# Will this change to a Trainium2 kernel pass its check?

The kernel runs 3 model parts in a row (starcoder3, gmlpb, pe) on the 8 cores of one Trainium2 chip. It is written with Tile and Bass and kept as a source tree under src/, which a build step joins into one file. The check builds it, runs it in the instruction-level simulator with the race detector on, and compares the outputs with a reference. The source before the change passes.

## The change

~~~diff
--- a/src/gmlpb/layer.py
+++ b/src/gmlpb/layer.py
@@ -68,5 +68,5 @@
         rows.collect(k, 0, "gm_x")
         block(k, 1, lambda: k.mem["gm_x"][:], meet, lambda: k.rest.send(meet, range(1, 3)))
         pe_layer.early_loads(k, "repeated", "gm_zr11")
-    return low
+    low.write()
 
--- a/src/pe/attend.py
+++ b/src/pe/attend.py
@@ -20,11 +20,11 @@
         bank=bank,
         last=head == HEADS - 1,
     )
-def run(k):
+def run(k, extra):
     m = k.mem
     weights, turned = Ring([f"pe_p{i}" for i in range(3)]), Ring([f"pe_pT{i}" for i in range(3)])
     att, banks = Attention(k, Ring(BANKS["scores"]), weights, turned, Ring(BANKS["turned"])), Ring(BANKS["beside"])
-    parts, scaled = Parts(k, banks), []
+    parts, scaled, work = Parts(k, banks), [], extra
     def project(t, j, mixed):
         cols = slice(512 * j, 512 * j + 512)
         pairs = [(m["pe_mix"][:, P * t : P * t + P], m["pe_wo"][:, 0, cols])]
@@ -33,7 +33,10 @@
         if i == 2:
             scaled.append(scale(k, 0))
         t, one = divmod(i - HEADS - 2, HEADS)
-        others = [lambda mixed: idle(k, (5, 4, 3)[min(i, 2)], banks)]
+        if i > HEADS * TILES + 2 - len(work):
+            others = [lambda mixed, one=work[i - HEADS * TILES - 3]: one(banks)]
+        else:
+            others = [lambda mixed: idle(k, (5, 4, 3)[min(i, 2)], banks)]
         return ([lambda mixed: project(t, one, mixed)] if 0 <= t < TILES else []) + others
     def mixed_out(t):
         return m["pe_mix"][:, P * t : P * t + P], k.bank(OUT)[:, 0:P]
--- a/src/pe/layer.py
+++ b/src/pe/layer.py
@@ -18,7 +18,7 @@
     k.stream.hold([behind])
     k.stream.send(what[name]())
 def late_loads(k):
-    k.stream.hold(["pe_h1"])
+    k.stream.hold(["sc_high_recv4"])
     k.stream.send([loads.weights(k, "down"), loads.weights(k, "up")])
 def send_parts(k, meet, pieces):
     for t, j in pieces:
@@ -26,7 +26,7 @@
 def gather(k, meet, name):
     for half in range(2):
         meet.gather_turned(k.mem[f"{name}{half}"][:], k.mem[f"{name}_own{half}"])
-def run(k, before):
+def run(k):
     m = k.mem
     y1 = Output(k, "y1", lambda t: m["gm_y"][16 * t : 16 * t + 16, :], 512, k.outs[1][:, :], range(4))
     quarters = [m[f"pe_out{q}"] for q in range(WIDTH // QUARTER)]
@@ -48,17 +48,15 @@
         k.rest.send(meet, range(3, 4))
         y1.send(meet)
         k.rest.fill("pe_h")
+        k.rest.send(meet, range(4, 5))
         late_loads(k)
         k.rest.sums(5)
-        for one in (*before, y1):
-            one.write()
+        high[0].send(meet)
+        y1.write()
         qkv.run(k)
         table(k, ACT.Exp)
-        k.rest.send(meet, range(4, 5))
-        high[0].send(meet)
-        attend.run(k)
+        attend.run(k, k.rest.pieces(5))
         send_parts(k, meet, [(t, j) for t in range(TILES) for j in range(COLS)])
-        k.rest.sums(5)
         late = [f"pe_recv{TILES - 1}{COLS - 1}"]
         k.sends.hold(late)
         for one in high[1:3]:
@@ -66,7 +64,7 @@
         k.stream.hold(late)
         for one in high[:2]:
             one.write()
-        warm(k, 10, "pe_parts")
+        warm(k, 8, "pe_parts")
         with section(k, "pe_mid"):
             sums, turns, spare = Ring([0, 1]), Ring([2, 3]), Ring([4])
             owned.collect_attention(k, sums)
@@ -80,7 +78,6 @@
         meet.phase_over()
         with section(k, "pe_scale"):
             owned.scale(k, 1)
-        k.sends.hold(["pe_h21"])
         for one in high[3:]:
             one.send(meet)
         owned.base(k, 1, lambda cols: m["pe_x4"][:, cols])
--- a/src/schedule.py
+++ b/src/schedule.py
@@ -25,6 +25,6 @@
     layer.queries(k)
     layer.attention(k)
     layer.mlp(k)
-    low = gm_layer.run(k)
-    pe_layer.run(k, [low])
+    gm_layer.run(k)
+    pe_layer.run(k)
 
--- a/src/starcoder3/down.py
+++ b/src/starcoder3/down.py
@@ -28,13 +28,17 @@
         k.pe.matmul(psum, picker(k, TILES - 1, ROWS), m[f"sc_low_recv{TILES - 1}"][:], start=True, stop=False)
         k.DVE.wait(k.PE.mark(k.pe.matmul(psum, w, m["sc_x1B"][:, 0:512], start=False, stop=True)))
         k.DVE.mark(k.dve.tensor_copy(m["sc_y0_last"][first:ROWS, :], psum[first:ROWS, :]))
-def high_rows(k, chunk, j, banks):
+def high_rows(k, chunk, j, banks, by_act=False):
     m, rows, cols, bank = k.mem, chunk.rows, slice(512 * j, 512 * j + 512), banks.take(k.PE)
     x1 = m[f"sc_x1{chunk.name}"]
     received = [m[f"sc_high_recv{t}"][:, 512 * (j - 1) : 512 * j] for t in chunk.tiles]
-    psum, summed = add_parts(k, bank, received, rows, [])
-    k.DVE.wait(summed)
-    point = k.DVE.mark(k.dve.tensor_tensor(x1[:, cols], psum, x1[:, cols], OP.add))
+    psum, summed = add_parts(k, bank, received, rows, [(m["ident"][0:rows, 0:rows], x1[:, cols])] if by_act else [])
+    if by_act:
+        k.ACT.wait(summed)
+        point = k.ACT.mark(k.act.copy(x1[:, cols], psum))
+    else:
+        k.DVE.wait(summed)
+        point = k.DVE.mark(k.dve.tensor_tensor(x1[:, cols], psum, x1[:, cols], OP.add))
     banks.free(point)
     return point
 assert COLS == 6
--- a/src/starcoder3/rest.py
+++ b/src/starcoder3/rest.py
@@ -36,6 +36,11 @@
                 down.high_rows(k, (A, B)[i // PIECES], 1 + i % PIECES, banks)
             banks.over(k)
         self.summed = steps.stop
+    def pieces(self, n):
+        steps = range(self.summed, self.summed + n)
+        self.summed = steps.stop
+        args = [((A, B)[i // PIECES], 1 + i % PIECES) for i in steps]
+        return [lambda banks, one=one: down.high_rows(self.k, *one, banks, by_act=True) for one in args]
     def output(self, tiles):
         k = self.k
         chunk = A if tiles.start < B.first else B
~~~

## Review

The change moves the attention-time sums of the high rows into pe/attend.py, moves two sends, turns a stream hold to another buffer, and writes the low output earlier. In which order do the sends, holds and sums of src/pe/layer.py stand around the moved lines?

~~~text
$ cat -n src/pe/layer.py | sed -n '1,80p'
1	from src.common.exchange import meeting
2	from src.common.kern import ACT
3	from src.common.order import Ring, section
4	from src.common.parts import Parts
5	from src.common.root import LastOutput, Output
6	from src.common.setup import idle, table, warm
7	from src.gmlpb import rows
8	from src.pe import attend, enter, loads, mlp, owned, qkv
9	from src.pe.config import COLS, QUARTER, TILES, WIDTH
10	def early_loads(k, name, behind):
11	    repeated = [("pe_scales", ("ls_a", "ls_m")), ("pe_bias", ("b_o", "b_down"))]
12	    what = {
13	        "tables": lambda: [loads.tables(k)],
14	        "qkv": lambda: [loads.w_qkv(k)],
15	        "o": lambda: [loads.weights(k, "o")],
16	        "repeated": lambda: [loads.repeated(k, *one) for one in repeated],
17	    }
18	    k.stream.hold([behind])
19	    k.stream.send(what[name]())
20	def late_loads(k):
21	    k.stream.hold(["pe_h1"])
22	    k.stream.send([loads.weights(k, "down"), loads.weights(k, "up")])
23	def send_parts(k, meet, pieces):
24	    for t, j in pieces:
25	        meet.scatter_rows((k.mem[f"pe_recv{t}{j}"][:], k.mem[f"pe_part{t}{j}"][:]))
26	def gather(k, meet, name):
27	    for half in range(2):
28	        meet.gather_turned(k.mem[f"{name}{half}"][:], k.mem[f"{name}_own{half}"])
29	def run(k, before):
30	    m = k.mem
31	    y1 = Output(k, "y1", lambda t: m["gm_y"][16 * t : 16 * t + 16, :], 512, k.outs[1][:, :], range(4))
32	    quarters = [m[f"pe_out{q}"] for q in range(WIDTH // QUARTER)]
33	    y2 = LastOutput(k, quarters, lambda t, cols: m[f"pe_y{cols.start // QUARTER}"][16 * t : 16 * t + 16, :], k.outs[2], range(TILES))
34	    recv = [m[f"pe_recv{t}{j}"][:] for t in range(TILES) for j in range(COLS)]
35	    high = [k.rest.output(range(t, t + 1)) for t in range(5)]
36	    roots = [one.all[:] for one in (y1, *high)] + [one[:] for one in quarters]
37	    outs = [m[f"pe_h{i}"][:] for i in range(2)] + recv + [m[f"pe_h2{i}"][:] for i in range(2)] + roots
38	    outs += k.rest.buffers(range(3, 5))
39	    n = len(outs) + len(quarters)
40	    rows.collect(k, 1, "gm_y")
41	    with meeting(k, outs, n=n, phases=2, roots=len(roots)) as meet:
42	        k.rest.fill("pe_norm")
43	        enter.stats(k)
44	        enter.norm(k)
45	        gather(k, meet, "pe_h")
46	        owned.base(k, 0, lambda cols: m["gm_y"][0:48, :])
47	        k.sends.hold(["pe_h1"])
48	        k.rest.send(meet, range(3, 4))
49	        y1.send(meet)
50	        k.rest.fill("pe_h")
51	        late_loads(k)
52	        k.rest.sums(5)
53	        for one in (*before, y1):
54	            one.write()
55	        qkv.run(k)
56	        table(k, ACT.Exp)
57	        k.rest.send(meet, range(4, 5))
58	        high[0].send(meet)
59	        attend.run(k)
60	        send_parts(k, meet, [(t, j) for t in range(TILES) for j in range(COLS)])
61	        k.rest.sums(5)
62	        late = [f"pe_recv{TILES - 1}{COLS - 1}"]
63	        k.sends.hold(late)
64	        for one in high[1:3]:
65	            one.send(meet)
66	        k.stream.hold(late)
67	        for one in high[:2]:
68	            one.write()
69	        warm(k, 10, "pe_parts")
70	        with section(k, "pe_mid"):
71	            sums, turns, spare = Ring([0, 1]), Ring([2, 3]), Ring([4])
72	            owned.collect_attention(k, sums)
73	            idle(k, 8, spare)
74	            owned.norm(k, turns)
75	            sums.over(k)
76	            turns.over(k)
77	            spare.over(k)
78	        table(k, ACT.Gelu_apprx_tanh)
79	        gather(k, meet, "pe_h2")
80	        meet.phase_over()
~~~

The listing shows the order: fill, late_loads, sums(5), writes, qkv, send of rest 4, high[0].send, attend.run, sums(5). What does the whole of src/starcoder3/rest.py set for sums, send, output, fill and buffers, and which counters does it keep?

~~~text
$ cat -n src/starcoder3/rest.py | sed -n '1,80p'
1	from src.common.arena import BANKS
2	from src.common.order import Ring, section
3	from src.common.parts import Parts
4	from src.common.root import Output
5	from src.starcoder3 import down
6	from src.starcoder3.config import A, B, COLS, TILES
7	PIECES = COLS - 1
8	ORDER = [(1, 1), *((0, j) for j in range(1, COLS)), *((1, j) for j in range(2, COLS))]
9	ORDER += [(t, j) for t in B.tiles for j in range(1, COLS)]
10	class Rest:
11	    def __init__(self, k, gaps):
12	        self.k, self.gaps, self.made, self.sent, self.summed, self.turn = k, gaps, 0, 0, 0, 0
13	    def fill(self, gap):
14	        k, groups = self.k, range(self.made, min(self.made + self.gaps[gap], PIECES * TILES))
15	        if not groups:
16	            return
17	        self.turn += 1
18	        with section(k, f"sc_rest{self.turn}"):
19	            parts = Parts(k, Ring(BANKS["rest"]), ("act",))
20	            for g in groups:
21	                down.group(k, parts, *ORDER[g])
22	            parts.banks.over(k)
23	        self.made = groups.stop
24	    def buffers(self, tiles):
25	        return [self.k.mem[f"sc_high_recv{t}"][:] for t in tiles]
26	    def send(self, meet, tiles):
27	        assert not any(t in tiles for t, _ in ORDER[self.made :])
28	        down.send(self.k, meet, "high", tiles)
29	        self.sent = tiles.stop
30	    def sums(self, n):
31	        k, steps = self.k, range(self.summed, self.summed + n)
32	        assert self.sent >= (A.n if steps.stop <= PIECES else TILES)
33	        with section(k, f"sc_sums{self.summed}"):
34	            banks = Ring(BANKS["rest"])
35	            for i in steps:
36	                down.high_rows(k, (A, B)[i // PIECES], 1 + i % PIECES, banks)
37	            banks.over(k)
38	        self.summed = steps.stop
39	    def output(self, tiles):
40	        k = self.k
41	        chunk = A if tiles.start < B.first else B
42	        def rows(t):
43	            first = 16 * (t - chunk.first)
44	            return k.mem[f"sc_x1{chunk.name}"][first : first + 16, 512:]
45	        out = k.outs[0][128 * tiles.start : 128 * tiles.stop, 512:]
46	        return Output(k, f"y0_high{tiles.start}", rows, 512 * PIECES, out, tiles)
~~~

rest.py shows sums advancing a counter with an assertion on sent. How do high_rows and send in src/starcoder3/down.py order their reads, and do they wait for received rows or for a writer of sc_x1?

~~~text
$ cat -n src/starcoder3/down.py | sed -n '1,80p'
1	from src.common.collect import add_parts, picker, shifted
2	from src.common.kern import OP
3	from src.common.order import section
4	from src.starcoder3.config import A, B, CHUNKS, COLS, P, ROWS, TILES, UP_BLOCKS
5	def group(k, parts, t, j):
6	    m, chunk = k.mem, A if t < B.first else B
7	    at = P * (t - chunk.first)
8	    pairs = [(m[f"sc_hid{chunk.name}{b}"][:, at : at + P], m[f"sc_wd{j}"][:, b, :]) for b in range(UP_BLOCKS)]
9	    if j == 0:
10	        parts.group(f"sc_low_part{t}", m[f"sc_low_part{t}"][:], pairs)
11	    else:
12	        parts.group(f"sc_high_part{t}", m[f"sc_high_part{t}"][:, 512 * (j - 1) : 512 * j], pairs)
13	def send(k, meet, which, tiles):
14	    pairs = [(k.mem[f"sc_{which}_recv{t}"][:], k.mem[f"sc_{which}_part{t}"][:]) for t in tiles]
15	    for some in [[pair] for pair in pairs] if which == "low" else [pairs]:
16	        meet.scatter_rows(*some)
17	def low_rows(k, bank):
18	    m, cols, rows = k.mem, slice(0, 512), 16 * (TILES - 1)
19	    received = [m[f"sc_low_recv{t}"][:] for t in range(TILES - 1)]
20	    residual = [(shifted(k, c.rows, 16 * c.first, rows), m[f"sc_x1{c.name}"][:, cols]) for c in CHUNKS]
21	    psum, summed = add_parts(k, bank, received, rows, residual)
22	    k.DVE.wait(summed)
23	    return k.DVE.mark(k.dve.tensor_copy(m["sc_y0"][:], psum))
24	def last_low_rows(k, bank):
25	    m, first = k.mem, 16 * (TILES - 1)
26	    with section(k, "sc_low_last"):
27	        psum, w = k.bank(bank)[0:ROWS, :], shifted(k, B.rows, 16 * B.first, ROWS)
28	        k.pe.matmul(psum, picker(k, TILES - 1, ROWS), m[f"sc_low_recv{TILES - 1}"][:], start=True, stop=False)
29	        k.DVE.wait(k.PE.mark(k.pe.matmul(psum, w, m["sc_x1B"][:, 0:512], start=False, stop=True)))
30	        k.DVE.mark(k.dve.tensor_copy(m["sc_y0_last"][first:ROWS, :], psum[first:ROWS, :]))
31	def high_rows(k, chunk, j, banks):
32	    m, rows, cols, bank = k.mem, chunk.rows, slice(512 * j, 512 * j + 512), banks.take(k.PE)
33	    x1 = m[f"sc_x1{chunk.name}"]
34	    received = [m[f"sc_high_recv{t}"][:, 512 * (j - 1) : 512 * j] for t in chunk.tiles]
35	    psum, summed = add_parts(k, bank, received, rows, [])
36	    k.DVE.wait(summed)
37	    point = k.DVE.mark(k.dve.tensor_tensor(x1[:, cols], psum, x1[:, cols], OP.add))
38	    banks.free(point)
39	    return point
40	assert COLS == 6
~~~

down.py shows high_rows taking a bank with banks.take(k.PE) and making DVE wait on its summed point; the matmul with ident is new in the by_act form. What does src/pe/attend.py do with idle, banks and the steps numbered i?

~~~text
$ cat -n src/pe/attend.py | sed -n '1,80p'
1	from src.common.arena import BANKS
2	from src.common.attention import Attention, Tile
3	from src.common.order import Ring
4	from src.common.parts import Parts
5	from src.common.setup import idle
6	from src.common.weave import run as run_woven
7	from src.common.weave import weave
8	from src.pe.config import COLS, DIM, HEADS, P, TILES, TOKENS
9	from src.pe.owned import scale
10	OUT = BANKS["mixed"]
11	def query_tile(k, t, head):
12	    m, dims, bank = k.mem, slice(DIM * head, DIM * head + DIM), OUT
13	    return Tile(
14	        query=lambda: m["pe_q"][dims, P * t : P * t + P],
15	        keys=lambda: m["pe_k"][dims, :],
16	        masks=[],
17	        value=lambda j: m["pe_v"][:, j, dims],
18	        n=TILES,
19	        out=lambda: k.bank(bank)[dims, 0:P],
20	        bank=bank,
21	        last=head == HEADS - 1,
22	    )
23	def run(k):
24	    m = k.mem
25	    weights, turned = Ring([f"pe_p{i}" for i in range(3)]), Ring([f"pe_pT{i}" for i in range(3)])
26	    att, banks = Attention(k, Ring(BANKS["scores"]), weights, turned, Ring(BANKS["turned"])), Ring(BANKS["beside"])
27	    parts, scaled = Parts(k, banks), []
28	    def project(t, j, mixed):
29	        cols = slice(512 * j, 512 * j + 512)
30	        pairs = [(m["pe_mix"][:, P * t : P * t + P], m["pe_wo"][:, 0, cols])]
31	        parts.group(f"pe_part{t}{j}", m[f"pe_part{t}{j}"][:], pairs, [[mixed[t], scaled]])
32	    def pieces(i):
33	        if i == 2:
34	            scaled.append(scale(k, 0))
35	        t, one = divmod(i - HEADS - 2, HEADS)
36	        others = [lambda mixed: idle(k, (5, 4, 3)[min(i, 2)], banks)]
37	        return ([lambda mixed: project(t, one, mixed)] if 0 <= t < TILES else []) + others
38	    def mixed_out(t):
39	        return m["pe_mix"][:, P * t : P * t + P], k.bank(OUT)[:, 0:P]
40	    def everything():
41	        steps = [query_tile(k, t, head) for t in range(TILES) for head in range(HEADS)]
42	        mixed = yield from weave(k, att, steps, HEADS, mixed_out, pieces)
43	        for i in range(len(steps) + 2, HEADS * (TILES + 1) + 2):
44	            for piece in pieces(i):
45	                piece(mixed)
46	        yield
47	    run_woven(k, "pe_att", att, banks, HEADS * TILES + 3, everything(), "pe_mix")
48	    assert COLS == HEADS and TOKENS == P * TILES
~~~

attend.py indexes work by i - HEADS*TILES - 3, which turns from -1 to 0 if i reaches HEADS*TILES + 3, and line 43 runs i to HEADS*(TILES+1)+1. What are HEADS and TILES in src/pe/config.py, so that the highest i can be found?

~~~text
$ cat -n src/pe/config.py | sed -n '1,60p'
1	P = 128
2	TOKENS, WIDTH, HIDDEN, CORES = 384, 1024, 4096, 8
3	KT, TILES = WIDTH // P, TOKENS // P
4	HALF = KT // 2
5	ROWS = 16 * TILES
6	HEADS, DIM = 2, 64
7	SCALE = 0.125
8	UP_BLOCKS = HIDDEN // CORES // P
9	COLS = WIDTH // 512
10	QUARTER = WIDTH // 4
~~~

Config gives HEADS 2, TILES 3, so HEADS*TILES is 6: the test in attend.py is i > 3 with five pieces, i = 4 gives index -5, and i = 9 gives index 0. Does weave call pieces for each i from 0 to 7, and does the woven runner call any piece twice?

~~~text
$ grep -rnE '.*' src/common/weave.py
1:from src.common.order import section
2:def weave(k, att, steps, heads, mixed_out, pieces, act_turns=lambda i: i % 3 == 2):
3:    mixed, n = {}, len(steps)
4:    for i in range(n + 2):
5:        work = list(pieces(i))
6:        for following in ([steps[0]] if i == 0 else []) + steps[i + 1 : i + 2]:
7:            att.begin(following)
8:        if i < n:
9:            att.middle(steps[i])
10:        for piece in work[: len(work) // 2]:
11:            piece(mixed)
12:        if 0 < i <= n:
13:            att.turn(steps[i - 1], act_turns(i))
14:        for piece in work[len(work) // 2 :]:
15:            piece(mixed)
16:        if i > 1:
17:            before = steps[i - 2]
18:            done = att.product(before)
19:            if before.last:
20:                u = (i - 2) // heads
21:                out, psum = mixed_out(u)
22:                k.ACT.wait(done)
23:                mixed[u] = att.out_credit[before.bank] = k.ACT.mark(k.act.copy(out, psum))
24:        yield i
25:    return mixed
26:def run(k, name, att, banks, iterations, it, mix, before=None, after=None):
27:    with section(k, name):
28:        if before:
29:            before()
30:        for _ in range(iterations):
31:            next(it)
32:        att.over(mix)
33:        banks.over(k)
34:        if after:
35:            after()
~~~

Weave calls pieces for i from 0 to 7 and attend.py adds 8 and 9, so the six values 4 to 9 meet indices -5 to -1 and then 0; piece 0 likely runs twice. What does src/common/order.py do in section, Ring.take, Ring.free and Ring.over?

~~~text
$ grep -rnE '.*' src/common/order.py
1:from contextlib import contextmanager
2:class Line:
3:    def __init__(self, k, engine, name):
4:        self.k, self.engine, self.count = k, engine, 0
5:        self.sem = k.tc.alloc_semaphore(name)
6:    def mark(self, instruction):
7:        instruction.then_inc(self.sem, 1)
8:        self.count += 1
9:        return self, self.count, self.k.section_id
10:    def wait(self, *points):
11:        for point in points:
12:            if isinstance(point, list):
13:                self.wait(*point)
14:            elif point and point[2] == self.k.section_id:
15:                self.engine.wait_ge(point[0].sem, point[1])
16:    def wait_own(self):
17:        self.engine.wait_ge(self.sem, self.count)
18:class Ring:
19:    def __init__(self, buffers):
20:        self.buffers, self.credit, self.turn, self.at = list(buffers), [None] * len(buffers), 0, 0
21:    def take(self, writer):
22:        self.at = self.turn % len(self.buffers)
23:        self.turn += 1
24:        writer.wait(self.credit[self.at])
25:        return self.buffers[self.at]
26:    def free(self, points, at=None):
27:        self.credit[self.at if at is None else at] = points
28:    def over(self, k):
29:        for name, points in zip(self.buffers, self.credit):
30:            if points:
31:                k.over(points, name)
32:@contextmanager
33:def section(k, name):
34:    k.section_id += 1
35:    for line in k.lines:
36:        line.count = 0
37:    k.touched, k.listed, k.users, done = {}, {}, {}, {}
38:    with k.tc.tile_critical(name=name, done=done):
39:        yield
40:        unnamed = set(k.users) - {tensor[:].tensor.name for tensor in k.touched.values()}
(49 lines in all)
~~~

A section resets the line counts and opens a tile_critical; wait skips points of an older section_id. What do add_parts and picker in src/common/collect.py do with residual pairs, and do their matmuls wait for an earlier ACT write of x1?

~~~text
$ grep -rnE '.*' src/common/collect.py
1:def picker(k, t, rows):
2:    return k.mem["pick"][:, 128 - 16 * t : 128 - 16 * t + rows]
3:def shifted(k, count, shift, rows):
4:    return k.mem["wide"][0:count, 128 - shift : 128 - shift + rows]
5:def add_parts(k, bank, received, rows, extra, between=lambda i: None):
6:    psum = k.bank(bank)[0:rows, 0 : received[0].shape[-1]]
7:    pairs = [(picker(k, t, rows), part) for t, part in enumerate(received)] + extra
8:    for i, (w, m) in enumerate(pairs):
9:        between(i)
10:        last = k.pe.matmul(psum, w, m, start=i == 0, stop=i == len(pairs) - 1)
11:    return psum, k.PE.mark(last)
~~~

add_parts accumulates residual pairs as extra matmuls into one bank and itself makes no wait on an earlier writer of x1. Where else is ident used, and what are the BANKS?

~~~text
$ grep -rnE '"ident"|"wide"|"pick"|"(beside|rest|mixed|scores|turned)"|BANKS =|gaps|Rest\(|\.fill\(|rest\.(send|sums)|low\.(send|write)|def (idle|scale)\b' src
src/starcoder3/layer.py:66:        parts = Parts(k, Ring(BANKS["rest"]), ("act",))
src/starcoder3/layer.py:115:        k.rest.fill("upB")
src/starcoder3/layer.py:125:        k.rest.fill("low0")
src/starcoder3/layer.py:129:        k.rest.fill("low1")
src/starcoder3/kv.py:9:        which = m["ident"][0:4, 0:4].unsqueeze(2).to_broadcast([4, 4, ROWS])
src/starcoder3/kv.py:22:        view, turned = flip(k, TURNED, [m["sc_v_own"][:, g, :] for g in range(2)], m["ident"][:], P)
src/starcoder3/q.py:45:                att.out_credit[BANKS["mixed"]] = point
src/starcoder3/rest.py:11:    def __init__(self, k, gaps):
src/starcoder3/rest.py:12:        self.k, self.gaps, self.made, self.sent, self.summed, self.turn = k, gaps, 0, 0, 0, 0
src/starcoder3/rest.py:14:        k, groups = self.k, range(self.made, min(self.made + self.gaps[gap], PIECES * TILES))
src/starcoder3/rest.py:19:            parts = Parts(k, Ring(BANKS["rest"]), ("act",))
src/starcoder3/rest.py:34:            banks = Ring(BANKS["rest"])
src/starcoder3/attend.py:8:OUT = BANKS["mixed"]
src/starcoder3/attend.py:32:        self.att, self.over = Attention(k, Ring(BANKS["scores"]), weights, turned, Ring(BANKS["turned"])), queries.over
src/starcoder3/attend.py:33:        self.banks = Ring(BANKS["beside"])
src/starcoder3/ln1.py:26:    return flip(k, BANKS["first_norm"][g], [block(n, j) for j in range(PIECE)], m["ident"][:], 16 * TILES)
src/starcoder3/ln1.py:37:        view, turned = flip(k, 5, [raw[:, j, :] for j in range(PIECE)], k.mem["ident"][:], 4 * PIECES)
src/starcoder3/ln1.py:55:                    turned = k.pe.transpose(view[64 * half : 64 * half + 64, j, :], block, m["ident"][:])
src/starcoder3/residual.py:22:def scale(k, chunk, g):
src/pe/owned.py:16:def scale(k, which):
src/pe/layer.py:42:        k.rest.fill("pe_norm")
src/pe/layer.py:48:        k.rest.send(meet, range(3, 4))
src/pe/layer.py:50:        k.rest.fill("pe_h")
src/pe/layer.py:52:        k.rest.sums(5)
src/pe/layer.py:57:        k.rest.send(meet, range(4, 5))
src/pe/layer.py:61:        k.rest.sums(5)
src/pe/enter.py:30:            view, turned = flip(k, 6 + i, [wide[:, t, :] for t in range(TILES)], m["ident"][:], P)
src/pe/attend.py:10:OUT = BANKS["mixed"]
src/pe/attend.py:26:    att, banks = Attention(k, Ring(BANKS["scores"]), weights, turned, Ring(BANKS["turned"])), Ring(BANKS["beside"])
src/pe/qkv.py:41:        view, turned = flip(k, 5, [value[:, P * i : P * i + P] for i in range(TILES)], m["ident"][:], P)
src/schedule.py:22:    k.rest = Rest(k, GAPS)
src/common/flip.py:24:    view, turned = flip(k, bank, [block(b) for b in blocks], k.mem["ident"][:], rows)
src/common/arena.py:5:BANKS = {
src/common/arena.py:6:    "scores": (0, 1),
src/common/arena.py:7:    "turned": (2, 3),
src/common/arena.py:8:    "mixed": 4,
src/common/arena.py:9:    "beside": (5, 6, 7),
src/common/arena.py:17:    "rest": (6, 7),
src/common/setup.py:6:NAMES = (("ident", 128), ("ones", 128), ("causal", 128), ("window", 128), ("half_turn", 128), ("pair_turn", 128), ("wide", 256), ("pick", 256))
src/common/setup.py:22:        consts.identity(k, k.mem["ident"][:])
(59 lines in all)
~~~

beside is banks 5, 6 and 7, apart from scores, turned and mixed. In src/common/parts.py, does Parts.group make PE wait for the mixed point that ACT marks in weave, so that a second run of piece 0 at i = 9 follows its first ACT write?

~~~text
$ grep -rnE '.*' src/common/parts.py
1:class Parts:
2:    def __init__(self, k, banks, engines=("act", "dve")):
3:        self.k, self.banks, self.turn, self.last = k, banks, 0, {}
4:        self.evacuate_by(engines)
5:    def evacuate_by(self, engines):
6:        k = self.k
7:        lines = {"act": (k.ACT, k.act.copy), "dve": (k.DVE, k.dve.tensor_copy)}
8:        self.engines = [lines[name] for name in engines]
9:    def group(self, name, out, pairs, ready=None):
10:        k = self.k
11:        bank = self.banks.take(k.PE)
12:        each = ready if isinstance(ready, list) else [ready] + [None] * len(pairs)
13:        psum = k.bank(bank)[0 : out.shape[0], 0 : out.shape[1]]
14:        for i, (w, m) in enumerate(pairs):
15:            k.PE.wait(each[i])
16:            product = k.pe.matmul(psum, w, m, start=i == 0, stop=i == len(pairs) - 1)
17:        product = k.PE.mark(product)
18:        line, copy = self.engines[self.turn % len(self.engines)]
19:        self.turn += 1
20:        line.wait(product)
21:        done = line.mark(copy(out, psum))
22:        self.banks.free(done)
23:        self.last.setdefault(name, {})[line] = done
24:        k.over([point for point in self.last[name].values() if point[2] == k.section_id], name)
25:        return done
~~~

Parts.group makes PE wait on ready, in which project passes mixed[t] and scaled; mixed[2] is marked by ACT at i = 7, after the ACT copy of i = 4, so a rerun at i = 9 is ordered. Is every fill of rest in src/ before the moved send of tile 4, and where is GAPS counted to 25 pieces?

~~~text
$ grep -rnE 'rest\.fill\(|GAPS|fill\(f?"|rest\.(send|sums|output|pieces|buffers)\(|"pe_h"' src
src/starcoder3/layer.py:115:        k.rest.fill("upB")
src/starcoder3/layer.py:125:        k.rest.fill("low0")
src/starcoder3/layer.py:129:        k.rest.fill("low1")
src/pe/layer.py:35:    high = [k.rest.output(range(t, t + 1)) for t in range(5)]
src/pe/layer.py:38:    outs += k.rest.buffers(range(3, 5))
src/pe/layer.py:42:        k.rest.fill("pe_norm")
src/pe/layer.py:45:        gather(k, meet, "pe_h")
src/pe/layer.py:48:        k.rest.send(meet, range(3, 4))
src/pe/layer.py:50:        k.rest.fill("pe_h")
src/pe/layer.py:52:        k.rest.sums(5)
src/pe/layer.py:57:        k.rest.send(meet, range(4, 5))
src/pe/layer.py:61:        k.rest.sums(5)
src/schedule.py:19:GAPS = {"upB": 1, "low0": 1, "low1": 1, "gm_norm": 2, "gm_h": 3, "gm_stats00": 1, "gm_stats01": 1, "gm_stats1": 2}
src/schedule.py:20:GAPS |= {"gm_parts0": 2, "gm_parts1": 2, "pe_norm": 2, "pe_h": 2}
src/schedule.py:22:    k.rest = Rest(k, GAPS)
src/gmlpb/layer.py:27:    k.rest.fill("gm_norm")
src/gmlpb/layer.py:35:    k.rest.fill("gm_h")
src/gmlpb/layer.py:48:        k.rest.fill("gm_stats1")
src/gmlpb/layer.py:52:            k.rest.fill(f"gm_stats0{half}")
src/gmlpb/layer.py:56:    k.rest.fill(f"gm_parts{b}")
src/gmlpb/layer.py:59:        k.rest.send(meet, range(1))
src/gmlpb/layer.py:63:    outs = buffers(k, 0) + buffers(k, 1) + [k.mem[f"sc_low_recv{TILES}"][:]] + k.rest.buffers(range(3)) + [low.all[:]]
src/gmlpb/layer.py:69:        block(k, 1, lambda: k.mem["gm_x"][:], meet, lambda: k.rest.send(meet, range(1, 3)))
~~~

The gaps total 1+1+1+2+2+3+3+1+1+2+2+2+2+2 = 25 groups, all of them before the moved send of tile 4, so the assertion in send holds. Which tiles and rows do chunks A and B have in src/starcoder3/config.py, and so which output rows would a twice-run piece 0 alter?

~~~text
$ grep -rnE '.*' src/starcoder3/config.py
1:P = 128
2:TOKENS, WIDTH, HIDDEN, CORES = 640, 3072, 6144, 8
3:HEADS, DIM = 3, 128
4:SCALE = 0.088388348
5:KT = WIDTH // P
6:TILES, WINDOW_TILES = 5, 4
7:UP_BLOCKS = HIDDEN // CORES // P
8:PIECE = 6
9:PIECES = KT // PIECE
10:COLS = WIDTH // 512
11:ROWS = 16 * TILES
12:class Chunk:
13:    def __init__(self, name, first, n):
14:        self.name, self.first, self.n = name, first, n
15:        self.size, self.rows = P * n, 16 * n
16:        self.tiles = range(first, first + n)
17:        self.cols = slice(P * first, P * first + self.size)
18:        self.at = slice(first, first + n)
19:A, B = Chunk("A", 0, 2), Chunk("B", 2, 3)
20:CHUNKS = (A, B)
21:def piece(rows, g):
22:    return rows[:, P * PIECE * g : P * PIECE * (g + 1)]
23:def block(rows, j):
24:    return rows.rearrange("r (p j) -> r j p", j=PIECE)[:, j, :]
~~~

Chunk B is tiles 2, 3 and 4 with 48 rows, so piece 0 is columns 512 to 1023 of sc_x1B. The index at i = 9 weighs most.

## Verdict

1. The change puts five sums for chunk B inside pe_att, with sc_x1B added on PE through ident and the result copied by ACT; it sends tile 4 and high[0] earlier, turns the stream hold of late_loads from pe_h1 to sc_high_recv4 and drops a hold on k.sends.
2. Before, rest.sums(5) ran each of the steps 5 to 9 once.
3. Now weave.py runs i = 0 to 7 and attend.py line 43 adds 8 and 9 (HEADS 2, TILES 3). The test is i > 6 + 2 - 5 = 3, and the index is i - 9: i = 4 to 8 give -5 to -1, and i = 9 gives 0, which is piece 0 again. high_rows changes sc_x1B in place, so columns 512 to 1023 likely receive the sum twice.
4. Race on that rerun: project at i = 9 makes PE wait for mixed[2], marked by ACT at i = 7 after the copy of i = 4. So that rerun is ordered.
5. Banks: beside is 5, 6, 7, apart from scores, turned and mixed; take waits for the point last stored as the credit of that bank.
6. Early send: 25 groups are made by pe_h, before the moved send of tile 4, so the assertion in send holds.
7. The hold on sc_high_recv4 follows its send.
8. Open: Tile's order without the hold on pe_h21 was not read; the sends are issued in the same program order on each core, so a block is unlikely.

Forecast: wrong values.

## The check

~~~text
tile_stack_starcoder3_gmlpb_pe.py: 50 modules, 2049 lines
Relative error of output 0 in the simulator: 1.544e-01
Relative error of output 1 in the simulator: 7.751e-03
Relative error of output 2 in the simulator: 8.249e-03
E   AssertionError: relative error 1.543883e-01 > 2e-2 in output 0
E   assert 0.154388254826129 < 0.02
1 failed
~~~

## Finding the cause

The check reported a relative error of 0.154 in output 0 and none over the limit in outputs 1 and 2, as a doubled piece of sc_x1B would give. What do the changed lines of src/pe/attend.py now read exactly, around the test on i and the index into work?

~~~text
$ cat -n src/pe/attend.py | sed -n '23,51p'
23	def run(k, extra):
24	    m = k.mem
25	    weights, turned = Ring([f"pe_p{i}" for i in range(3)]), Ring([f"pe_pT{i}" for i in range(3)])
26	    att, banks = Attention(k, Ring(BANKS["scores"]), weights, turned, Ring(BANKS["turned"])), Ring(BANKS["beside"])
27	    parts, scaled, work = Parts(k, banks), [], extra
28	    def project(t, j, mixed):
29	        cols = slice(512 * j, 512 * j + 512)
30	        pairs = [(m["pe_mix"][:, P * t : P * t + P], m["pe_wo"][:, 0, cols])]
31	        parts.group(f"pe_part{t}{j}", m[f"pe_part{t}{j}"][:], pairs, [[mixed[t], scaled]])
32	    def pieces(i):
33	        if i == 2:
34	            scaled.append(scale(k, 0))
35	        t, one = divmod(i - HEADS - 2, HEADS)
36	        if i > HEADS * TILES + 2 - len(work):
37	            others = [lambda mixed, one=work[i - HEADS * TILES - 3]: one(banks)]
38	        else:
39	            others = [lambda mixed: idle(k, (5, 4, 3)[min(i, 2)], banks)]
40	        return ([lambda mixed: project(t, one, mixed)] if 0 <= t < TILES else []) + others
41	    def mixed_out(t):
42	        return m["pe_mix"][:, P * t : P * t + P], k.bank(OUT)[:, 0:P]
43	    def everything():
44	        steps = [query_tile(k, t, head) for t in range(TILES) for head in range(HEADS)]
45	        mixed = yield from weave(k, att, steps, HEADS, mixed_out, pieces)
46	        for i in range(len(steps) + 2, HEADS * (TILES + 1) + 2):
47	            for piece in pieces(i):
48	                piece(mixed)
49	        yield
50	    run_woven(k, "pe_att", att, banks, HEADS * TILES + 3, everything(), "pe_mix")
51	    assert COLS == HEADS and TOKENS == P * TILES
~~~

Line 36 admits i from 4 upward and line 37 indexes with i - 9, so the lines read confirm that i = 9 takes work[0] after i = 4 took work[-5]. With the index bounded to negative values, does output 0 come back under the limit of 2e-2?

The message names output 0, with relative error 0.154 against 0.02; outputs 1 and 2 are within the limit. In src/pe/attend.py HEADS * TILES is 6 and work holds five sums. Line 36 is true for i > 6 + 2 - 5 = 3, so for i = 4 to 9: weave calls pieces up to i = 7, and line 46 adds 8 and 9. Line 37 takes work[i - 9], which is work[-5] to work[-1] for i = 4 to 8 and work[0] for i = 9. work[-5] and work[0] are the same sum, chunk B with j = 1. high_rows with by_act writes recv + sc_x1B back into sc_x1B, so the second run adds the received parts again to columns 512 to 1023. The new test on line 36 set it off, since it has no upper bound.

~~~diff
--- a/src/pe/attend.py
+++ b/src/pe/attend.py
@@ -33,7 +33,7 @@
         if i == 2:
             scaled.append(scale(k, 0))
         t, one = divmod(i - HEADS - 2, HEADS)
-        if i > HEADS * TILES + 2 - len(work):
+        if -len(work) <= i - HEADS * TILES - 3 < 0:
             others = [lambda mixed, one=work[i - HEADS * TILES - 3]: one(banks)]
         else:
             others = [lambda mixed: idle(k, (5, 4, 3)[min(i, 2)], banks)]
~~~

Each of the five sums likely runs once, at i = 4 to 8, and i = 9 returns to the idle matmuls on the same ring. Output 0 likely falls below 2e-2, outputs 1 and 2 keep errors near 8e-3, and the check likely passes.

~~~text
tile_stack_starcoder3_gmlpb_pe.py: 50 modules, 2049 lines
Relative error of output 0 in the simulator: 5.286e-03
Relative error of output 1 in the simulator: 7.751e-03
Relative error of output 2 in the simulator: 8.249e-03
1 passed
~~~

## Why

In src/pe/attend.py the changed test on i was true for i = 4 to 9, six steps, while work held five sums. The index i - 9 ran from -5 to -1 and then reached 0, so the sum for chunk B with j = 1 was taken at i = 4 and again at i = 9. high_rows writes its result back into sc_x1B, so the second run added the received parts again in columns 512 to 1023. That kernel failed with relative error 0.154 in output 0. Bounding the test, the one line edited, brought that error to 5.286e-03 and left the printed errors of outputs 1 and 2 unchanged; the check passed. In these runs, an in-place sum taken twice gave wrong values, and with each sum taken once the check passed.

Read before the verdict: src/pe/layer.py:1-80, src/starcoder3/rest.py:1-80, src/starcoder3/down.py:1-80, src/pe/attend.py:1-80, src/pe/config.py:1-60.
